# Will this change to a Trainium2 kernel pass its check?

The kernel runs 3 model parts in a row (pythia, gemma, granited) on the 8 cores of one Trainium2 chip. It is written with Tile and Bass and kept as a source tree under src/, which a build step joins into one file. The check builds it, runs it in the instruction-level simulator with the race detector on, and compares the outputs with a reference. The source before the change passes.

## The change

~~~diff
--- a/src/gemma/down.py
+++ b/src/gemma/down.py
@@ -6,38 +6,47 @@
 from src.gemma.config import COLS, D, NG, NT
 from src.gemma.consts import row_gain
 from src.gemma.oproj import my_share, scale, share
-from src.gemma.plan import allocate_down
+from src.gemma.plan import allocate_down, allocate_sums
 NEXT = 32
 STEP = 6
 ORDER = [(r, g, j) for some in (range(3), (3,)) for g in range(NG) for r in some for j in range(3)]
 def partial(k, t, half):
     return [(k.hid[t, g][:, r, j, :], k.w_down[9 * r + 3 * g + j][half]) for r, g, j in ORDER]
+def accumulated(k, t, half):
+    ps = k.bank("down", [P, COLS])
+    yield from accumulating(k.nc, ps[:], partial(k, t, half), range(STEP - 1, len(ORDER) - 1, STEP))
+    return ps
 def product(k, t):
     nc, send, z = k.nc, k.z_send[t % 2], k.zg[t % 2]
-    steps = range(STEP - 1, len(ORDER), STEP)
-    ps = k.bank("down", [P, COLS])
-    yield from accumulating(nc, ps[:], partial(k, t, 0), steps)
+    ps = yield from accumulated(k, t, 0)
     nc.scalar.copy(send[:], ps[:])
-    k.ex_out.to_mate(lambda rank: k.z_recv[t][:], lambda rank: send[:], k.z_recv[t])
-    ps = k.bank("down", [P, COLS])
-    yield from accumulating(nc, ps[:], partial(k, t, 1), steps)
+    k.ex_z.to_mate(lambda rank: k.z_recv[t][:], lambda rank: send[:], k.z_recv[t])
+    yield
+    ps = yield from accumulated(k, t, 1)
     nc.vector.tensor_tensor(out=z[:], in0=ps[:], in1=k.z_recv[t][:], op=ALU.add)
     my_share(k, t, "z", z[:])
     times(nc, z[:], z[:], k.g_m2[:])
+    yield
 def finish(k, t):
     add_scaled(k.nc, k.out_mine[t][:], k.zg[t % 2][:], scale(k, t, "z"), k.x1[:, t, :])
-    rows, mine, n = k.out_rows[t], k.out_mine[t], 0 if t else NEXT
-    if n:
-        k.ex_out.all_gather(row_halves(lambda rank, part: rows[part, rank, :], mine[0:n]), rows[0:n], n // 2)
-    k.ex_out.root(rows[n:P], mine[n:P], lambda rank: rows[n:P, rank, :])
+def to_all(k):
+    rows, mine = k.out_rows[0], k.out_mine[0][0:NEXT]
+    k.ex_rows.all_gather(row_halves(lambda rank, part: rows[part, rank, :], mine), rows[0:NEXT], NEXT // 2)
+def to_root(k, t):
+    n = 0 if t else NEXT
+    rows = k.out_rows[t][n:P]
+    k.ex_rows.root(rows, k.out_mine[t][n:P], lambda rank: rows[:, rank, :])
 def store_tile(k, t):
-    store(k, k.nc.sync, slice(P * t, P * t + P), slice(0, D), k.out_rows[t][:].rearrange("p r c -> p (r c)"))
+    store(k, k.nc.scalar, slice(P * t, P * t + P), slice(0, D), k.out_rows[t][:].rearrange("p r c -> p (r c)"))
 def next_rows(k):
     return k.out_rows[0][0:NEXT].rearrange("p r c -> p (r c)")[:, 0:2048]
+def open_sums(k):
+    allocate_sums(k)
+    row_gain(k, k.g_m2, 1)
+    k.ex_z = open_block(k, "gemma_z", [k.rows["z"], *k.z_recv], 2 * NT, 4)
 def begin(k):
-    k.map.free("xs")
-    k.g_m2 = row_gain(k, k.map.tile("xs", "g_m2", [P, COLS], F32), 1)
     allocate_down(k)
-    k.ex_out = open_block(k, "gemma_out", [k.rows["z"], *k.z_recv, *k.out_rows], 3 * NT + 1, 6)
     return [product(k, t) for t in range(NT)]
+def open_rows(k):
+    k.ex_rows = open_block(k, "gemma_rows", k.out_rows, NT + 1, 3)
 
--- a/src/gemma/oproj.py
+++ b/src/gemma/oproj.py
@@ -13,7 +13,7 @@
     nc.tensor.matmul(ps[:], k.tok[t]["mine"][:, i : i + 1], k.consts.ident32[:], start=True, stop=True)
     row = k.row[n][32 * t : 32 * t + 1, :]
     nc.scalar.copy(row, ps[:])
-    block = k.ex_out if n == "z" else k.ex_mix
+    block = k.ex_z if n == "z" else k.ex_mix
     block.everyone(k.rows[n][32 * t : 32 * t + 8, :], row, "R p q -> S (R p) q")
 def output_projection(k, t):
     y = k.bank("y", [P, COLS])
--- a/src/gemma/plan.py
+++ b/src/gemma/plan.py
@@ -77,11 +77,16 @@
     for t in tiles:
         for g in range(NG):
             k.hid[t, g] = k.map.tile(f"hid{t}", f"hid{t}{g}", [P, N_CORES // 2, 3, P])
+def allocate_sums(k):
+    m = k.map
+    m.free("xs")
+    k.g_m2 = m.tile("xs", "g_m2", [P, COLS], F32)
+    k.z_recv = [*m.tiles("zr", "z_recv", NT - 1, [P, COLS], F32), m.tile("xs", "z_recv_last", [P, COLS], F32)]
+    k.rows["z"] = m.tile("tok", "rows_z", [P, P], F32)
 def allocate_down(k):
     m = k.map
     k.out_rows = m.tiles("out", "out_rows", NT, [P, N_CORES, COLS])
     k.out_mine = m.tiles("mine", "out_mine", NT, [P, COLS])
     k.zg, k.z_send = (m.tiles("mine", name, 2, [P, COLS], F32) for name in ("zg", "z_send"))
-    k.z_recv = [*m.tiles("zr", "z_recv", NT - 1, [P, COLS], F32), m.tile("xs", "z_recv_last", [P, COLS], F32)]
-    k.row["z"], k.rows["z"] = m.tile("mine", "row_z", [P, P], F32), m.tile("mine", "rows_z", [P, P], F32)
+    k.row["z"] = m.tile("mine", "row_z", [P, P], F32)
 
--- a/src/granited/loads.py
+++ b/src/granited/loads.py
@@ -2,7 +2,7 @@
 from src.common.stream import Batches, Load, whole
 from src.granited.config import E, HID, KCH, LAYERS, OWN
 from src.granited.plan import place
-PLAN = (2, 3, 3, 1, 1, 1, 2, 5, 2, 3, 3, 3, 2, 2)
+PLAN = (2, 3, 3, 1, 1, 1, 1, 1, 5, 2, 6, 4, 1, 2)
 def tile(k, name, layer, shape):
     region = place(name, layer)
     k.map.free(region)
@@ -36,7 +36,7 @@
 def batches(k):
     units = [partial(kc, k, 0)]
     for l in range(LAYERS):
-        units += [partial(load, k, l) for load in (wkv, wq, vc, wo)]
+        units += [partial(load, k, l) for load in ((wq, vc, wo, wkv) if l else (wkv, wq, vc, wo))]
         units += [partial(wgu, k, l, quarter) for quarter in range(4)]
         units += [partial(wd, k, l, a) for a in range(2)]
         units += [partial(kc, k, l + 1)] * (l + 1 < LAYERS)
--- a/src/granited/plan.py
+++ b/src/granited/plan.py
@@ -6,7 +6,7 @@
 SLOTS = (
     (0, 1, 2, 3, 4, 5, 6, 0, 1, 2),
     (3, 7, 4, 5, 6, 0, 1, 2, 8, 9),
-    (10, 12, 13, 14, 11, 3, 7, 4, 5, 6),
+    (10, 12, 13, 14, 3, 7, 4, 5, 6, 0),
 )
 def place(name, layer):
     return f"s{SLOTS[layer][UNITS.index(name)]}"
--- a/src/schedule.py
+++ b/src/schedule.py
@@ -2,7 +2,7 @@
 from src.common.relay import Relay
 from src.gemma import loads as gemma_loads
 from src.gemma import plan as gemma_plan
-from src.gemma.down import begin as down_begin, finish, next_rows, store_tile
+from src.gemma.down import begin as down_begin, finish, next_rows, open_rows, open_sums, store_tile, to_all, to_root
 from src.gemma.gate_up import later_groups
 from src.gemma.heads import first_pair, first_tile, fold_gains, k_and_v, open_kv, second_pair
 from src.gemma.middle import first_group, late_attention
@@ -57,28 +57,36 @@
     k.loads, k.keys_relay = granited_loads.batches(k), Relay(k, "keys", ("pe", "dve", "act"))
     load_small(k)
     k.loads.advance()
-    later_groups(g, k.loads.advance)
+    def behind_second():
+        k.loads.advance()
+        open_sums(g)
+    later_groups(g, behind_second)
     k.loads.advance()
     (p0, p1, p2, p3), steps = down_begin(g), prepare(k)
+    run(p0, 6)
+    g.ex_hid.settle()
+    open_rows(g)
+    run(steps, 1)
     run(p0)
-    g.ex_hid.settle()
-    run(steps, 1)
-    run(p1, 2)
+    run(p1, 1)
     share(g, 0, "z")
-    run(p1, 4)
+    run(p1, 5)
     run(steps)
     finish(g, 0)
+    to_all(g)
     run(p1)
     take_input(k, next_rows(g))
     k.behind_send = {
         (0, "scores"): [lambda: share(g, 1, "z"), lambda: run(p2, 1)],
-        (0, "mix"): [lambda: run(p2, 4), lambda: finish(g, 1), lambda: run(p2, 1), lambda: store_tile(g, 0)],
-        (0, "x"): [lambda: run(p2)],
-        (0, "hid"): [lambda: run(p3, 1), lambda: share(g, 2, "z"), lambda: run(p3, 5), lambda: store_tile(g, 1)],
-        (0, "out"): [lambda: run(p3, 4), lambda: finish(g, 2), lambda: run(p3), k.loads.advance],
-        (1, "scores"): [lambda: share(g, 3, "z")],
-        (1, "mix"): [lambda: finish(g, 3), lambda: store_tile(g, 2)],
-        (1, "hid"): [lambda: store_tile(g, 3), g.ex_out.settle],
+        (0, "mix"): [lambda: to_root(g, 0), lambda: run(p2, 4), lambda: finish(g, 1), lambda: to_root(g, 1)],
+        (0, "x"): [lambda: run(p2), k.loads.advance],
+        (0, "hid"): [lambda: run(p3, 1), lambda: share(g, 2, "z"), lambda: run(p3, 5), lambda: store_tile(g, 0)],
+        (0, "out"): [lambda: run(p3), lambda: finish(g, 2), k.loads.advance],
+        (1, "scores"): [lambda: to_root(g, 2), lambda: share(g, 3, "z")],
+        (1, "mix"): [lambda: finish(g, 3), lambda: store_tile(g, 1)],
+        (1, "hid"): [lambda: store_tile(g, 2)],
+        (2, "scores"): [lambda: to_root(g, 3)],
+        (2, "hid"): [lambda: store_tile(g, 3), g.ex_z.settle, g.ex_rows.settle],
     }
     first_layer(k)
     return k
~~~

## Review

The diff moves the z sums, the row gathers and the granited loads, so memory and slot placement decide first. This call asks from the plan.py hunk where allocate_sums and allocate_down place their tiles and which regions those names stand for.

~~~text
$ cat -n src/gemma/plan.py | sed -n '1,80p'
1	from src.common.arena import Map
2	from src.common.base import F32, N_CORES, P
3	from src.common.layer import Layer
4	from src.gemma.config import COLS, D, HD, KD, NG, NT, T
5	def begin(program, ins, out):
6	    k = Layer(program, Map(program.arena, "gemma"), ins, out)
7	    m, k.w_down, k.hid = k.map, [], {}
8	    k.ga_raw = m.tile("first", "ga_raw", [P, KD])
9	    k.g2_raw = m.tile("first", "g2_raw", [1, 2, COLS])
10	    k.gm_raw = m.tile("first", "gm_raw", [P, 2])
11	    k.gr_raw = m.tile("first", "gr_raw", [16, 2])
12	    k.junk = m.tile("first", "junk", [P, COLS])
13	    k.sx, k.sx_eps, k.ra = (m.tile("first", name, [P, NT], F32) for name in ("sx", "sx_eps", "ra"))
14	    k.ga = m.tile("first", "ga", [P, KD], F32)
15	    k.xs = m.tile("xs", "xs", [P, NT, COLS])
16	    k.wq = m.tile("w_qkv", "wq", [P, KD, HD])
17	    k.wk = m.tile("w_qkv", "wk", [P, KD, P])
18	    k.wv = m.tile("w_qkv", "wv", [P, KD, P])
19	    k.wo = m.tile("wo", "wo", [P, 16, COLS])
20	    k.w_rest = {name: m.tile("wr", f"{name}_rest", [P, 2, k.ins[name].shape[1]]) for name in ("w_gate", "w_up")}
21	    k.w_all = {(name, 0): m.tile("w0", f"{name}0", [P, 16, 384]) for name in ("w_gate", "w_up")}
22	    return k
23	def allocate_attention(k):
24	    m = k.map
25	    k.xT = [m.tile(name, name, [P, KD, 256]) for name in ("xT0", "xT1")]
26	    k.k_raw = m.tiles("qkv", "k_raw", 2, [P, 2, 256])
27	    k.v = m.tiles("qkv", "v", 2, [P, 2, 2, P])
28	    k.kT = m.tiles("qkv", "kT", 2, [P, 2, 256])
29	    k.rot_raw = m.tile("qkv", "rot_raw", [P, 2, NT, P])
30	    k.cs = m.tile("qkv", "cs", [P, 3, T])
31	    k.rot = m.tile("qkv", "rot", [P, 2, NT, P])
32	    k.tmp_k = m.tiles("qkv", "tmp_k", 2, [P, 2, 256])
33	    k.tmp_q = m.tiles("qkv", "tmp_q", 2, [P, 2, P])
34	    k.q_raw = m.tiles("qkv", "q_raw", 2, [P, 2, P])
35	    k.k_mine = m.tiles("q", "k_mine", 2, [P, 256])
36	    k.v_mine = m.tiles("q", "v_mine", 2, [P, 2, P])
37	    k.qT = m.tiles("q", "qT", NT, [P, 2, P])
38	    k.mix = m.tiles("q", "mix", NT, [P, 2, P])
39	    k.mixT = m.tiles("mixT", "mixT", NT, [P, N_CORES, 2, P])
40	    k.junk_x = m.tile("att", "junk_x", [P, D])
41	    k.mask = m.tile("low", "mask", [P, 3, P])
42	    k.att = [
43	        {
44	            "th": m.tile("att", f"th{i}", [P, 384], F32),
45	            "p": m.tile("att", f"p{i}", [P, 384]),
46	            "pT": m.tile("att", f"pT{i}", [P, 384]),
47	            "st": m.tile("low", f"st{i}", [P, 8], F32),
48	        }
49	        for i in range(2)
50	    ]
51	    k.row = {n: m.tile("low", f"row_{n}", [P, P], F32) for n in "yx"}
52	    k.rows = {n: m.tile("low", f"rows_{n}", [P, P], F32) for n in "yx"}
53	    k.zeros = m.tile("low", "zeros", [P, 256])
54	def allocate_mlp(k):
55	    m = k.map
56	    k.g_a2 = m.tile("low", "g_a2", [P, COLS], F32)
57	    k.yg = m.tiles("yg", "yg", NT, [P, COLS], F32)
58	    both = [(m.tile("h2", f"h_main{t}", [P, 16, P]), m.tile("h2", f"h_rest{t}", [P, 2, P])) for t in range(NT)]
59	    k.h_main, k.h_rest = zip(*both)
60	    k.tok = [
61	        {
62	            "mine": m.tile("tok", f"mine{t}", [P, 8], F32),
63	            "r": m.tile("tok", f"r{t}", [P, 8], F32),
64	        }
65	        for t in range(NT)
66	    ]
67	    k.x1 = m.tile("x1", "x1", [P, NT, COLS])
68	    k.x1T = [(m.tile("x1T", f"x1T{t}", [P, 2, P]), m.tile("x1T", f"x1r{t}", [16, 2, P])) for t in range(NT)]
69	    k.r2 = m.tile("mlp", "r2", [P, NT, P], F32)
70	    k.diag = m.tile("low", "diag", [P, P], F32)
71	    gate = m.tile("mlp", "gate", [P, 3, P], F32)
72	    gelu, up = m.tiles("mlp", "gelu", 2, [P, 3, P]), m.tiles("mlp", "up", 1, [P, 3, P])
73	    up.append(m.tile("low", "up1", [P, 3, P]))
74	    k.gu = [{"gate": gate, "gelu": gelu[i], "up": up[i]} for i in range(2)]
75	    k.hid_mine = m.tiles("mlp", "hid_mine", 3, [P, 3, P])
76	def allocate_hidden(k, tiles):
77	    for t in tiles:
78	        for g in range(NG):
79	            k.hid[t, g] = k.map.tile(f"hid{t}", f"hid{t}{g}", [P, N_CORES // 2, 3, P])
80	def allocate_down(k):
~~~

The lines showed region names per tile, with tok holding mine and r and low holding the masks, but no offsets. Map is imported on line 1 from src/common/arena.py; src/common/plan.py may hold offsets likewise. This call asks where src/common/arena.py gets region bounds and what free does.

~~~text
$ cat -n src/common/arena.py | sed -n '1,80p'
1	from src.common.base import BF16, BYTES, F32
2	from src.common.plan import ALIGN, BANKS, REGIONS, check
3	BANK_BYTES = 2048
4	def tile_bytes(shape, dtype):
5	    size = BYTES[dtype]
6	    for n in shape[1:]:
7	        size *= n
8	    return (size + ALIGN - 1) // ALIGN * ALIGN
9	def by_slice(steps, tiles):
10	    return [(tile, i) for (a, b), tile in zip(steps, tiles) for i in range(b - a)]
11	class Arena:
12	    def __init__(self, sbuf, psum):
13	        check()
14	        self.sbuf, self.psum, self.made = sbuf, psum, 0
15	    def bank(self, n, shape, dtype=F32, name="ps"):
16	        self.made += 1
17	        return self.psum.tile(list(shape), dtype, name=f"{name}_{self.made}", offset=n * BANK_BYTES)
18	class Map:
19	    def __init__(self, arena, layer):
20	        self.arena, self.regions, self.banks = arena, REGIONS[layer], BANKS.get(layer, {})
21	        self.used, self.turns = dict.fromkeys(self.regions, 0), {}
22	        self.calls = dict.fromkeys(self.banks, 0)
23	    def _reserve(self, region, name, size):
24	        start, room = self.regions[region]
25	        at = self.used[region]
26	        assert at + size <= room, (region, name, at, size, room)
27	        self.used[region] = at + size
28	        return start + at
29	    def tile(self, region, name, shape, dtype=BF16):
30	        at = self._reserve(region, name, tile_bytes(shape, dtype))
31	        return self.arena.sbuf.tile(list(shape), dtype, name=name, offset=at)
32	    def tiles(self, region, name, n, shape, dtype=BF16):
33	        return [self.tile(region, f"{name}{i}", shape, dtype) for i in range(n)]
34	    def turn(self, region, name, shape, dtype=BF16, n=2):
35	        size = tile_bytes(shape, dtype)
36	        if (region, name) not in self.turns:
37	            self.turns[region, name] = [self._reserve(region, name, n * size), size, 0]
38	        at, room, count = ring = self.turns[region, name]
39	        assert size <= room, (region, name, size, room)
40	        ring[2] += 1
41	        return self.arena.sbuf.tile(list(shape), dtype, name=name, offset=at + count % n * room)
42	    def free(self, *regions):
43	        for region in regions:
44	            self.used[region] = 0
45	            for key in [k for k in self.turns if k[0] == region]:
46	                del self.turns[key]
47	    def bank(self, use, shape, dtype=F32):
48	        banks = self.banks[use]
49	        n = banks[self.calls[use] % len(banks)]
50	        self.calls[use] += 1
51	        return self.arena.bank(n, shape, dtype, use)
~~~

The arena lines answered it: offsets come from REGIONS and banks from BANKS in src/common/plan.py, and free resets a region's used count and drops its turns. This call asks for the start and size of xs, zr, tok, mine, out and the granited slots, and the bank lists.

~~~text
$ cat -n src/common/plan.py | sed -n '1,80p'
1	SBUF_BYTES = 212480
2	ALIGN = 32
3	def stack(at, **sizes):
4	    out = {}
5	    for name, size in sizes.items():
6	        assert size % ALIGN == 0, (name, size)
7	        out[name] = (at, size)
8	        at += size
9	    assert at <= SBUF_BYTES, (out, at)
10	    return out
11	REGIONS = {
12	    "shared": stack(210688, shared=1792),
13	    "pythia": {
14	        **stack(0, wup=51200, hmT=20480, head=89600),
15	        **stack(161280, att=28960, hid=10240, mix=3072, early=4480, late=2656),
16	        **stack(0, res=10560, part0=5120),
17	        **stack(16384, y=20480),
18	        **stack(64512, part1=5120, spare=4096),
19	        **stack(94720, dn=66560, recv=20480, sum=7680),
20	    },
21	    "gemma": {
22	        **stack(36864, w_qkv=18432, xT0=9216, xT1=9216, wo=9216, wr=9216, w0=24576, qkv=18432, mixT=16384, q=8192),
23	        **stack(184320, low=5920, att=12384),
24	        **stack(159744, h2=18432, yg=4608),
25	        **stack(0, w1=24576),
26	        **stack(135168, w2=24576),
27	        **stack(36864, hid0=9216, hid1=9216, hid2=9216, hid3=9216),
28	        **stack(190240, x1T=4096, mlp=8288, tok=928, first=2176, xs=2304, x1=2656),
29	        **stack(24576, down1=12288),
30	        **stack(159744, out=18432),
31	        **stack(82944, mine=9216),
32	        **stack(112896, zr=3840),
33	    },
34	    "granited": {
35	        **stack(116736, kv_raw=4096, kv=4096, s0=8192, small=2048),
36	        **stack(0, s1=8192, s2=8192, s3=8192),
37	        **stack(135168, s4=8192, s5=8192, s6=8192),
38	        **stack(36864, act=6144, xm=2048),
39	        **stack(46080, gain=2048, recv2=3968, xt=1024),
40	        **stack(55296, s7=8192),
41	        **stack(64512, s8=8192),
42	        **stack(24576, s9=8192, rows=4096),
43	        **stack(73728, s10=8192, s11=8192),
44	        **stack(92160, s12=8192, s13=8192, s14=8192),
45	        **stack(178176, recv=6144, const=18304),
46	        **stack(184320, gain_rows=4096),
47	    },
48	}
49	LIVE = (
50	    "pythia: wup hmT head att hid mix early late",
51	    "pythia: wup hmT dn att hid mix early late",
52	    "pythia: res part0 y part1 spare dn recv sum hid mix late, gemma: w_qkv wo wr first",
53	    "pythia: res part0 y part1 spare recv sum late, gemma: w_qkv first xT0 wo wr w0 qkv mixT q att xs",
54	    "pythia: y, gemma: w_qkv first xT0 xT1 h2 wo wr w0 qkv mixT q low att xs",
55	    "gemma: w_qkv first xT1 h2 yg wo wr w0 qkv mixT q low att tok xs x1",
56	    "gemma: w1 hid0 hid1 hid2 hid3 h2 yg wo wr w0 mixT low x1T mlp tok first xs x1",
57	    "gemma: w1 down1 hid0 hid1 hid2 hid3 h2 wo wr w0 w2 low x1T mlp tok first xs x1, granited: kv_raw kv s0 small,"
58	    "shared: shared",
59	    "gemma: down1 hid0 hid1 hid2 hid3 wo w0 out mine tok first xs x1,"
60	    "granited: kv_raw kv s0 small s1 s2 s3 s4 s5 s6 const recv",
61	    "gemma: down1 hid1 hid2 hid3 wo zr out mine tok first xs x1,"
62	    "granited: kv_raw kv s0 small s1 s2 s3 s4 s5 s6 const recv act xm",
63	    "gemma: down1 hid2 hid3 wo zr out mine tok first xs x1,"
64	    "granited: kv_raw kv s0 small s1 s2 s3 s4 s5 s6 const recv act xm gain recv2 xt",
65	    "gemma: down1 hid3 wo zr out mine tok first xs x1,"
66	    "granited: kv_raw kv s0 small s1 s2 s3 s4 s5 s6 s7 const recv act xm gain recv2 xt",
67	    "gemma: out mine tok first xs x1, granited: kv_raw kv s0 small s1 s2 s3 s4 s5 s6 s7 s8 s9 s10 s12 s13 s14 const"
68	    " recv act xm gain recv2 xt, shared: shared",
69	    "granited: kv_raw kv s0 small s1 s2 s3 s4 s5 s6 s7 s8 s9 rows s10 s11 s12 s13 s14 const recv act xm gain recv2 xt",
70	)
71	BANKS = {
72	    "pythia": {
73	        "warm": (3,), "ga": (6,), "rot": (2,), "norm": (4, 5, 6, 7), "norm3": (6, 7, 6), "qkv": (0, 1, 2, 3, 4, 5),
74	        "qkt": (0, 1, 5, 6), "scores": (2,), "probs": (3,), "values": (7,), "mix": (6,), "bup": (6,),
75	        "up": (4, 5, 0, 1), "down": (0, 1, 2, 3), "sums": (4, 5),
76	    },
77	    "gemma": {
78	        "xT": (0, 1, 6), "k": (2,), "v": (3,), "rot": (7,), "q": (4, 5),
79	        "scores": (2, 7, 6, 6), "probs": (3, 1, 1, 1), "mix": (3, 7, 7, 7),
80	        "gain": (0, 2), "warm": (4, 5, 5, 5), "row": (*9 * (1,), 0, 0, 0), "y": (2, 3), "mean_y": (0,), "mean_x": (6,), "x1T": (0, 7),
~~~

The lines of src/common/plan.py answered it, but for the rest of the bank lists. The slot hunk in src/granited/plan.py needs its users too. This call asks which units the slots hold, from which slot a unit starts, and what the old and new slot orders share.

~~~text
$ cat -n src/schedule.py | sed -n '1,80p'
1	from src.common.order import run
2	from src.common.relay import Relay
3	from src.gemma import loads as gemma_loads
4	from src.gemma import plan as gemma_plan
5	from src.gemma.down import begin as down_begin, finish, next_rows, store_tile
6	from src.gemma.gate_up import later_groups
7	from src.gemma.heads import first_pair, first_tile, fold_gains, k_and_v, open_kv, second_pair
8	from src.gemma.middle import first_group, late_attention
9	from src.gemma.oproj import share
10	from src.granited import loads as granited_loads
11	from src.granited import plan as granited_plan
12	from src.granited.config import LAYERS
13	from src.granited.consts import load_small
14	from src.granited.layers import first_layer, layer, prepare, take_input
15	from src.pythia import loads as pythia_loads
16	from src.pythia import plan as pythia_plan
17	from src.pythia.down import down as pythia_down
18	from src.pythia.head import head
19	from src.pythia.second import second
20	from src.pythia.up import up_beside_attention, up_rest
21	def pythia_stages(program, ins, out):
22	    k = pythia_plan.begin(program, ins, out)
23	    k.loads = pythia_loads.batches(k)
24	    k.loads.advance()
25	    head(k)
26	    second(k)
27	    k.loads.advance()
28	    up_beside_attention(k)
29	    up_rest(k)
30	    return k
31	def pythia_to_gemma(program, p, ins, out):
32	    parts = pythia_down(p)
33	    run(parts, 1)
34	    k = gemma_plan.begin(program, ins, out)
35	    k.loads = gemma_loads.batches(k)
36	    k.loads.advance()
37	    p.beside = fold_gains(k)
38	    run(parts, 1)
39	    k.x = p.y
40	    gemma_plan.allocate_attention(k)
41	    k.loads.advance()
42	    open_kv(k)
43	    first_tile(k)
44	    run(parts, 1)
45	    k.loads.advance(p.last_sum)
46	    run(parts)
47	    first_pair(k)
48	    k_and_v(k)
49	    p.sums.settle()
50	    return k
51	def gemma_stages(k):
52	    second_pair(k)
53	    late_attention(k)
54	    first_group(k)
55	def gemma_to_granited(program, g, ins, out):
56	    k = granited_plan.begin(program, ins, out)
57	    k.loads, k.keys_relay = granited_loads.batches(k), Relay(k, "keys", ("pe", "dve", "act"))
58	    load_small(k)
59	    k.loads.advance()
60	    later_groups(g, k.loads.advance)
61	    k.loads.advance()
62	    (p0, p1, p2, p3), steps = down_begin(g), prepare(k)
63	    run(p0)
64	    g.ex_hid.settle()
65	    run(steps, 1)
66	    run(p1, 2)
67	    share(g, 0, "z")
68	    run(p1, 4)
69	    run(steps)
70	    finish(g, 0)
71	    run(p1)
72	    take_input(k, next_rows(g))
73	    k.behind_send = {
74	        (0, "scores"): [lambda: share(g, 1, "z"), lambda: run(p2, 1)],
75	        (0, "mix"): [lambda: run(p2, 4), lambda: finish(g, 1), lambda: run(p2, 1), lambda: store_tile(g, 0)],
76	        (0, "x"): [lambda: run(p2)],
77	        (0, "hid"): [lambda: run(p3, 1), lambda: share(g, 2, "z"), lambda: run(p3, 5), lambda: store_tile(g, 1)],
78	        (0, "out"): [lambda: run(p3, 4), lambda: finish(g, 2), lambda: run(p3), k.loads.advance],
79	        (1, "scores"): [lambda: share(g, 3, "z")],
80	        (1, "mix"): [lambda: finish(g, 3), lambda: store_tile(g, 2)],
~~~

The two listings show that zr is 112896 to 116736, which lies inside w0 at 92160 to 116736, and that slots s0 to s14 have fixed bytes; src/schedule.py lines 60 to 80 give part of the order, and which unit a slot holds stays unseen. This call asks which weights src/gemma/gate_up.py reads around the advance hook that now opens the sums.

~~~text
$ cat -n src/gemma/gate_up.py | sed -n '1,80p'
1	from src.common.base import P
2	from src.common.exchange import row_halves
3	from src.common.matmul import accumulate
4	from src.common.relay import Relay
5	from src.common.vector import gelu, times
6	from src.gemma.config import NT
7	NAMES = ("w_gate", "w_up")
8	BUFFERS = 5
9	class Unit:
10	    def __init__(self, k, g, t, n, use):
11	        self.k, self.g, self.t, self.b = k, g, t, k.gu[n % 2]
12	        self.ps = {name: k.bank(use, [P, 3, P]) for name in NAMES}
13	        self.r2 = k.r2[:, t : t + 1, :].to_broadcast([P, 3, P])
14	        self.h = k.hid_mine[n % BUFFERS]
15	    def matmuls(self, name, j):
16	        k, g, t = self.k, self.g, self.t
17	        main, rest, f = k.w_all[name, g][:, :, P * j : P * j + P], k.w_rest[name], P * (3 * g + j)
18	        pairs = [(main[:, c, :], k.h_main[t][:, c, :]) for c in range(16)]
19	        pairs += [(rest[:, c, f : f + P], k.h_rest[t][:, c, :]) for c in range(2)]
20	        return accumulate(k.nc, self.ps[name][:, j, :], pairs)
21	    def gate(self):
22	        return times(self.k.nc, self.b["gate"][:], self.ps["w_gate"][:], self.r2)
23	    def gelu(self):
24	        return gelu(self.k.nc, self.b["gelu"][:], self.b["gate"][:])
25	    def up(self):
26	        return times(self.k.nc, self.b["up"][:], self.ps["w_up"][:], self.r2)
27	    def product(self):
28	        return times(self.k.nc, self.h[:], self.b["gelu"][:], self.b["up"][:])
29	def gate_up(k, g, t, n):
30	    unit = Unit(k, g, t, n, "unit")
31	    for j in range(3):
32	        for name in NAMES:
33	            unit.matmuls(name, j)
34	        yield
35	    unit.gate()
36	    unit.gelu()
37	    unit.up()
38	    unit.product()
39	def gate_up_relay(k, g, t, n):
40	    relay = k.gu_relay
41	    unit = Unit(k, g, t, n, "unit_relay")
42	    with relay.section(f"gate_up{n}"):
43	        full = []
44	        for name in NAMES:
45	            for j in range(3):
46	                last = unit.matmuls(name, j)
47	            full.append(relay.signal("pe", last))
48	        relay.finished(full[1], [*(k.w_all[name, g] for name in NAMES), *k.w_rest.values(), k.h_main[t], k.h_rest[t]])
49	        relay.wait("dve", full[0])
50	        gate = relay.signal("dve", unit.gate())
51	        relay.finished(gate, [unit.ps["w_gate"]])
52	        relay.wait("act", gate)
53	        gelu = relay.signal("act", unit.gelu())
54	        relay.finished(gelu, [unit.b["gate"]])
55	        relay.wait("dve", full[1])
56	        up = relay.signal("dve", unit.up())
57	        relay.finished(up, [unit.ps["w_up"], k.r2])
58	        relay.wait("dve", gelu)
59	        relay.wait("dve", up)
60	        relay.finished(relay.signal("dve", unit.product()), [unit.b["gelu"], unit.b["up"], unit.h])
61	def send_hidden(k, g, t, n):
62	    hid = k.hid[t, g]
63	    k.ex_hid.to_half(row_halves(lambda rank, rows: hid[rows, rank % 4], k.hid_mine[n % BUFFERS]), hid, 32, n)
64	def later_groups(k, behind):
65	    k.gu_relay = Relay(k, "gate_up", ("pe", "dve", "act"))
66	    k.loads.advance()
67	    n = NT
68	    for g in (1, 2):
69	        for t in range(NT):
70	            if n >= BUFFERS:
71	                k.ex_hid.release(k.hid_mine[n % BUFFERS])
72	            gate_up_relay(k, g, t, n)
73	            send_hidden(k, g, t, n)
74	            n += 1
75	        if g == 1:
76	            behind()
~~~

The layout lines gave bytes per slot. From the hunks in src/granited/loads.py, this call asks how each batch of PLAN is cut from the units, and where a weight's tile and wait are made, so that old and new batches can be lined up with their advance calls.

~~~text
$ cat -n src/granited/loads.py | sed -n '1,50p'
1	from functools import partial
2	from src.common.stream import Batches, Load, whole
3	from src.granited.config import E, HID, KCH, LAYERS, OWN
4	from src.granited.plan import place
5	PLAN = (2, 3, 3, 1, 1, 1, 2, 5, 2, 3, 3, 3, 2, 2)
6	def tile(k, name, layer, shape):
7	    region = place(name, layer)
8	    k.map.free(region)
9	    out = k.streamed[name, layer] = k.map.tile(region, f"{name}_{layer}", [128] + shape)
10	    return out
11	def of(k, layer, *names):
12	    return [k.streamed[name, layer] for name in names]
13	def rows(k, name, l):
14	    return k.ins[name][l].rearrange("(p c) n -> p c n", c=KCH)
15	def wq(k, l):
16	    return [whole(tile(k, "wq", l, [KCH, 256]), rows(k, "w_q", l))]
17	def wkv(k, l):
18	    for name in ("wk", "wv"):
19	        k.streamed[name, l] = k.map.turn("kv_raw", name, [128, KCH, E], n=1)
20	    return [whole(k.streamed[name, l], rows(k, "w_" + name[1], l)) for name in ("wk", "wv")]
21	def kc(k, l):
22	    src = k.ins["k_past"][l].rearrange("b o (q s) e -> (b o q) s e", q=4)
23	    out = tile(k, "kc", l, [64 * E])
24	    return [Load([out], [(out[:].rearrange("p (s e) -> p s e", e=E), src)])]
25	def vc(k, l):
26	    src = k.ins["v_past"][l].rearrange("(b1 b2) o (p c) e -> (b2 o p) b1 (c e)", b2=2, c=4)
27	    return [whole(tile(k, "vc", l, [16, 4 * E]), src)]
28	def wo(k, l):
29	    return [whole(tile(k, "wo", l, [KCH, OWN]), k.ins["w_o"][l].rearrange("(c p) n -> p c n", p=128))]
30	def wgu(k, l, quarter):
31	    out, chunks = tile(k, f"wgu{quarter}", l, [2, 4, HID]), slice(4 * quarter, 4 * quarter + 4)
32	    return [Load([out], [(out[:, i], rows(k, name, l)[:, chunks, :]) for i, name in enumerate(("w_gate", "w_up"))])]
33	def wd(k, l, a):
34	    src = k.ins["w_down"][l].rearrange("(a p c) n -> a p c n", a=2, c=KCH)
35	    return [whole(tile(k, f"wd{a}", l, [KCH, OWN]), src[a])]
36	def batches(k):
37	    units = [partial(kc, k, 0)]
38	    for l in range(LAYERS):
39	        units += [partial(load, k, l) for load in (wkv, wq, vc, wo)]
40	        units += [partial(wgu, k, l, quarter) for quarter in range(4)]
41	        units += [partial(wd, k, l, a) for a in range(2)]
42	        units += [partial(kc, k, l + 1)] * (l + 1 < LAYERS)
43	    return Batches(k.stream, "granited", units, PLAN)
~~~

The lines of src/granited/loads.py take a unit's slot from place. This call asks, from the names in the diff, where advance, UNITS, open_block, ex_out, row_gain, wkv, k.wkv and the layer hooks stand in src, so that each advance can be put in program order.

~~~text
$ grep -rnE 'advance|UNITS|open_block\(|ex_out|row_gain|"xs"|k\.xs|w_wkv|\.wkv|\.wq\b|behind_send|"down"|LAYERS|def accumulating' src
src/pythia/sums.py:18:    k.sums = open_block(k, "pythia_sums", [g.recv for g in k.groups] + k.y, 2 * len(k.groups), 6)
src/pythia/down.py:22:    banks = [k.bank("down", [P, CW]) for _ in range(2)]
src/pythia/down.py:32:    k.down_relay, k.beside = Relay(k, "down", ("pe", "act")), {}
src/pythia/attention.py:55:    k.rest_block = open_block(k, "pythia_rest", [k.mixR], 1, 1)
src/schedule.py:12:from src.granited.config import LAYERS
src/schedule.py:24:    k.loads.advance()
src/schedule.py:27:    k.loads.advance()
src/schedule.py:36:    k.loads.advance()
src/schedule.py:41:    k.loads.advance()
src/schedule.py:45:    k.loads.advance(p.last_sum)
src/schedule.py:59:    k.loads.advance()
src/schedule.py:60:    later_groups(g, k.loads.advance)
src/schedule.py:61:    k.loads.advance()
src/schedule.py:73:    k.behind_send = {
src/schedule.py:78:        (0, "out"): [lambda: run(p3, 4), lambda: finish(g, 2), lambda: run(p3), k.loads.advance],
src/schedule.py:81:        (1, "hid"): [lambda: store_tile(g, 3), g.ex_out.settle],
src/schedule.py:90:    for n in range(1, LAYERS):
src/gemma/down.py:7:from src.gemma.consts import row_gain
src/gemma/down.py:18:    ps = k.bank("down", [P, COLS])
src/gemma/down.py:21:    k.ex_out.to_mate(lambda rank: k.z_recv[t][:], lambda rank: send[:], k.z_recv[t])
src/gemma/down.py:22:    ps = k.bank("down", [P, COLS])
src/gemma/down.py:31:        k.ex_out.all_gather(row_halves(lambda rank, part: rows[part, rank, :], mine[0:n]), rows[0:n], n // 2)
src/gemma/down.py:32:    k.ex_out.root(rows[n:P], mine[n:P], lambda rank: rows[n:P, rank, :])
src/gemma/down.py:38:    k.map.free("xs")
src/gemma/down.py:39:    k.g_m2 = row_gain(k, k.map.tile("xs", "g_m2", [P, COLS], F32), 1)
src/gemma/down.py:41:    k.ex_out = open_block(k, "gemma_out", [k.rows["z"], *k.z_recv, *k.out_rows], 3 * NT + 1, 6)
src/gemma/consts.py:12:def row_gain(k, out, i):
src/gemma/plan.py:15:    k.xs = m.tile("xs", "xs", [P, NT, COLS])
src/gemma/plan.py:16:    k.wq = m.tile("w_qkv", "wq", [P, KD, HD])
src/gemma/plan.py:85:    k.z_recv = [*m.tiles("zr", "z_recv", NT - 1, [P, COLS], F32), m.tile("xs", "z_recv_last", [P, COLS], F32)]
src/gemma/middle.py:43:    k.ex_hid = open_block(k, "gemma_hid", list(k.hid.values()), 12, 5)
src/gemma/middle.py:67:    k.loads.advance(k.last_x1T)
src/gemma/loads.py:9:    return [whole(k.ga_raw, k.ins["g_a"].rearrange("(p k) -> p k", p=P)), *k_and_v, in_steps(k.wq, rows("w_q"), 6)]
src/gemma/qkv.py:55:        pairs = [(k.wq[:, c, P * h : P * h + P], k.xT[t // 2][:, c, cols]) for c in range(KD)]
src/gemma/heads.py:8:from src.gemma.consts import make_mask, one_plus, row_gain
src/gemma/heads.py:16:        3: lambda: fold_gain(k, k.wq),
src/gemma/heads.py:19:    k.ex_kv = open_block(k, "gemma_kv", [*k.k_raw, *k.v], 4, 4)
src/gemma/heads.py:29:        own_columns(k, k.xs[:, t, :], k.x[t], COLS)
src/gemma/heads.py:73:    k.ex_mix = open_block(k, "gemma_mix", [*k.mixT, *k.rows.values()], 12, 6)
src/gemma/heads.py:90:    k.ex_h = open_block(k, "gemma_h", [*k.h_main, *k.h_rest], 8, 4)
(79 lines in all)
~~~

The lines showed relay units reading w_all for g 1 and 2 in later_groups, with the hook after g 1. row_gain now sits inside that loop, so banks decide. From the grep line src/gemma/down.py:39 this call asks for the rest of BANKS, which give gain, row, unit_relay and down.

~~~text
$ cat -n src/common/plan.py | sed -n '77,125p'
77	    "gemma": {
78	        "xT": (0, 1, 6), "k": (2,), "v": (3,), "rot": (7,), "q": (4, 5),
79	        "scores": (2, 7, 6, 6), "probs": (3, 1, 1, 1), "mix": (3, 7, 7, 7),
80	        "gain": (0, 2), "warm": (4, 5, 5, 5), "row": (*9 * (1,), 0, 0, 0), "y": (2, 3), "mean_y": (0,), "mean_x": (6,), "x1T": (0, 7),
81	        "r2": (6,), "unit": (4, 5, 2, 3), "unit_relay": (2, 3, 4, 5, 0, 1), "mean_z": (4,),
82	        "down": (6, 7, 6, 7, 5, 0, 5, 0),
83	    },
84	    "granited": {"s": (6,), "kt": (5, 0, 5, 0, 6, 7, 6, 7, 5, 0, 5, 0), "mm": (1, 2, 3), "small": (4,)},
85	}
86	def check():
87	    for line in LIVE:
88	        used = []
89	        for part in line.split(","):
90	            layer, names = part.strip().split(":")
91	            used += [(*REGIONS[layer][name], f"{layer} {name}") for name in names.split()]
92	        used.sort()
93	        for (a, size, one), (b, _, other) in zip(used, used[1:]):
94	            assert a + size <= b, f"{one} overlaps {other}: {line}"
~~~

The same lines left the weights of the down product and the stages unseen. This call asks, from the names down1, w0 and w_down, what src/gemma/loads.py sets there.

~~~text
$ grep -rnE . src/gemma/loads.py
1:from functools import partial
2:from concourse import bass
3:from src.common.base import N_CORES, P
4:from src.common.stream import Batches, Load, in_steps, whole
5:from src.gemma.config import COLS
6:def projections(k):
7:    rows = lambda name: k.ins[name].rearrange("(p k) c -> p k c", p=P)
8:    k_and_v = [in_steps(k.wk, rows("w_k"), 6), in_steps(k.wv, rows("w_v"), 6)]
9:    return [whole(k.ga_raw, k.ins["g_a"].rearrange("(p k) -> p k", p=P)), *k_and_v, in_steps(k.wq, rows("w_q"), 6)]
10:def tables(k):
11:    parts = [(k.rot_raw[:, i, :, :], k.ins[n].rearrange("(t p) e -> p t e", p=P)) for i, n in enumerate(("cos", "sin"))]
12:    return [Load([k.rot_raw], parts)]
13:def small_gains(k):
14:    rows = [(k.g2_raw[:, i, :], k.ins[n].rearrange("(o c) -> o c", o=1)) for i, n in enumerate(("g_a2", "g_m2"))]
15:    main, rest = k.ins["g_m"][0:256], k.ins["g_m"][256:288]
16:    return [
17:        Load([k.g2_raw], rows),
18:        whole(k.gm_raw, main.rearrange("(p j) -> p j", j=2)),
19:        whole(k.gr_raw, rest.rearrange("(i j) -> i j", j=2)),
20:    ]
21:def output_weights(k):
22:    return [in_steps(k.wo, k.ins["w_o"].rearrange("(k p) c -> p k c", p=P), 2)]
23:def rest(k, name):
24:    w, pieces = k.w_rest[name], []
25:    for r in range(N_CORES):
26:        rows = k.ins[name][COLS * r + 256 : COLS * (r + 1), :].rearrange("(i j) c -> i j c", j=2)
27:        pieces.append((w[16 * r : 16 * r + 16, :, :], rows))
28:    return [Load([w], pieces)]
29:def main_rows(k, name, g, step):
30:    if (name, g) not in k.w_all:
31:        k.w_all[name, g] = k.map.tile(f"w{g}", f"{name}{g}", [P, 16, 384])
32:    w, cols = k.w_all[name, g], slice(384 * g, 384 * (g + 1))
33:    dst = w[:].rearrange("p (R j) c -> p R j c", j=2)
34:    src = k.ins[name].rearrange("(R q) c -> R q c", q=COLS)[:, 0:256, cols].rearrange("R (p j) c -> p R j c", j=2)
35:    pieces = [(r, j) for r in range(0, N_CORES, step) for j in range(2)]
36:    return [Load([w], [(dst[:, r : r + step, j, :], src[:, r : r + step, j, :]) for r, j in pieces])]
37:def down(k, region, count):
38:    k.map.free(region)
39:    rows, loads = k.ins["w_down"].rearrange("(n i p) c -> n p i c", p=P, i=2), []
40:    own = (k.rank(k.nc.sync) & 1) * COLS
(53 lines in all)
~~~

The hooks in src/schedule.py name scores, mix, x, hid and out. The wkv load moved behind wo for later layers, so its readers and its advance matter. This call asks where src/granited/attention.py reads wk, wv and the hooks, and in what order.

~~~text
$ cat -n src/granited/attention.py | sed -n '45,124p'
45	    ps, ms = qkv_matmuls(k, xg, wq, wkv, lambda: mean_square(k, parts, c["ones"][:]))
46	    r = rstd(k, ms)
47	    qkv = act(k, "qkv", [128, 3, BATCH])
48	    s.copy(qkv[:], ps[:])
49	    s.preload_act_table(ACTF.Exp)
50	    rot, rot_k = rotate(k, qkv)
51	    if l == 0:
52	        k.loads.advance(k.last_rotated)
53	    v.tensor_mul(
54	        c["qx"][:, 0 : 32 * BATCH].rearrange("p (b f) -> p b f", f=32)[:, :, 0:GRP],
55	        rot[:].rearrange("p g b -> p b g"), r[:].unsqueeze(2).to_broadcast([128, BATCH, GRP]),
56	    )
57	    v.tensor_mul(c["kt"][:, :, 128:129], rot_k[:].unsqueeze(2), r[:].unsqueeze(2))
58	    return qkv, r
59	def new_values(k, qkv, r):
60	    vrep = act(k, "vrep", [128, BATCH, GRP])
61	    spread = lambda t: t.unsqueeze(2).to_broadcast([64, BATCH, GRP])
62	    k.nc.gpsimd.tensor_mul(vrep[64:128], spread(qkv[64:128, 2, :]), spread(r[64:128, :]))
63	    vx = k.bank("small", [128, E], BF16)
64	    k.nc.tensor.transpose(vx[:], vrep[64:128].rearrange("p b g -> p (b g)"), k.consts.ident[64:128, 64:128])
65	    return vx
66	def spread_probs(k, p):
67	    v, s, t, ident, ptx = k.nc.vector, k.nc.scalar, k.nc.tensor, k.consts.ident, k.const["ptx"]
68	    blocks = ptx[:, :, 0 : 16 * 32].rearrange("p a (b f) -> p a b f", f=32)
69	    for cc in range(2):
70	        pt = k.bank("mm", [128, 2, 128], BF16)
71	        for h in range(2):
72	            for b2 in range(2):
73	                t.transpose(pt[64 * b2 : 64 * b2 + 64, h, :], p[:, cc, 64 * h : 64 * h + 64], ident[:])
74	        src = pt[:].rearrange("p h (b x g) -> p h b x g", x=2, g=GRP)
75	        even = v.tensor_copy(blocks[0:64, 2 * cc : 2 * cc + 2, :, 0:4], src[0:64, :, :, 0])
76	        odd = s.copy(blocks[64:128, 2 * cc : 2 * cc + 2, :, 4:8], src[64:128, :, :, 1])
77	        apart(k.tc, odd, even, "one PSUM bank, but different quadrants")
78	def value_matmuls(k, vc):
79	    ptx, mix = k.const["ptx"], k.bank("mm", [128, E])
80	    for cc in range(2):
81	        for h in range(2):
82	            for i in range(4):
83	                for j in range(4):
84	                    b1, c4 = 4 * j + i, 2 * h + cc
85	                    lo = 32 * b1 - 8 * i
86	                    probs, values = ptx[:, 2 * cc + h, lo : lo + 32], vc[:, b1, E * c4 : E * c4 + E]
87	                    first, last = (cc, h, i) == (0, 0, 0), (cc, h, i) == (1, 1, 3)
88	                    blockwise(k.nc, mix[32 * j : 32 * j + 32, :], probs, values, first, last)
89	    return mix
90	def attention(k, l, xt, gain, wkv):
91	    v, s, t = k.nc.vector, k.nc.scalar, k.nc.tensor
92	    qkv, r = projections(k, l, xt, gain, wkv)
93	    s_ps = scores(k)
94	    vx = new_values(k, qkv, r)
95	    behind(k, l, "scores")
96	    bias, sums, pn, tot, rinv, pr = (small(k, name, 1) for name in ("bias", "sums", "pn", "tot", "rinv", "pr"))
97	    row_shift(k.nc, bias[:], s_ps[:, :, 0:129])
98	    p = act(k, "p", [128, 2, 128])
99	    exp_rows(k.nc, p[:], s_ps[:, :, 0:128], bias[:], total=sums[:])
100	    exp_rows(k.nc, pn[:], s_ps[:, 0, 128:129], bias[:])
101	    spread_probs(k, p)
102	    v.tensor_add(tot[:], sums[:], pn[:])
103	    v.reciprocal(rinv[:], tot[:])
104	    v.tensor_mul(pr[:], pn[:], rinv[:])
105	    vxp = act(k, "vxp", [128, E], F32)
106	    v.tensor_scalar(out=vxp[:], in0=vx[:], scalar1=pr[:], scalar2=None, op0=ALU.mult)
107	    s.preload_act_table(ACTF.Sqrt)
108	    mix = value_matmuls(k, *of(k, l, "vc"))
109	    mixn = act(k, "mixn", [128, E])
110	    add_scaled(k.nc, mixn[:], mix[:], rinv[:], vxp[:])
111	    mt = k.bank("mm", [64, 128], BF16)
112	    gate = t.transpose(mt[:], mixn[:], k.consts.ident[:])
113	    send = k.map.turn("act", "mix_send", [64, 2, 2 * BATCH])
114	    by_group = mt[:].rearrange("p (b g1 g0) -> p g0 g1 b", g1=2, g0=2)
115	    v.tensor_copy(send[:].rearrange("p g0 (g1 b) -> p g0 g1 b", g1=2), by_group)
116	    k.loads.advance(gate)
117	    mg = k.recv["mg", l % 2]
118	    k.ex.all_gather(lambda rank: [(mg[64 * g0 : 64 * g0 + 64, rank, :], send[:, g0, :]) for g0 in range(2)], mg, 32)
119	    return mg
~~~

The lines showed advance once after rotation in layer 0 and once per layer at the mix transpose, and down cuts w_down into a region given by its caller. The diff adds an advance behind (0, x). This call asks which advance calls and waits src/granited/layers.py holds, and where wkv is read.

~~~text
$ cat -n src/granited/layers.py | sed -n '1,80p'
1	from src.common.base import ACTF
2	from src.common.exchange import open_block
3	from src.common.handover import own_columns
4	from src.granited.attention import attention, behind
5	from src.granited.config import LAYERS, OWN
6	from src.granited.consts import (
7	    build_early, build_late, build_patterns, build_rotations, gain_tile, transpose_rows, zero_backgrounds,
8	)
9	from src.granited.keys import BLOCKS, join_kv, key_blocks
10	from src.granited.mlp import down, mlp
11	from src.granited.residual import add_and_gather, finish, open_output, project_out, transpose_own
12	def prepare(k):
13	    build_early(k)
14	    build_patterns(k)
15	    zero_backgrounds(k)
16	    k.gains = transpose_rows(k, k.gain_rows[:], "const", "gains")
17	    build_rotations(k)
18	    build_late(k)
19	    yield
20	    key_blocks(k, 0, BLOCKS[:2])
21	    key_blocks(k, 0, BLOCKS[2:])
22	    k.loads.advance()
23	    k.wkv = join_kv(k, 0)
24	def take_input(k, x):
25	    k.gain_a = gain_tile(k, "g_a", 0)
26	    k.ex = open_block(k, "granited", list(k.recv.values()), 4 * LAYERS - 1, 2)
27	    k.nc.scalar.preload_act_table(ACTF.Sqrt)
28	    k.xt = transpose_rows(k, x, "xt", "xt_in")
29	    own_columns(k, k.own[:], x, OWN)
30	def first_layer(k):
31	    mg = attention(k, 0, k.xt, k.gain_a, k.wkv)
32	    k.xr = transpose_own(k)
33	    behind_attention(k, 0, mg)
34	def layer(k, l):
35	    gain = gain_tile(k, "g_a", l)
36	    wkv = join_kv(k, l)
37	    behind_attention(k, l, attention(k, l, k.xt, gain, wkv))
38	def behind_attention(k, l, mg):
39	    behind(k, l, "mix")
40	    gain = gain_tile(k, "g_m", l)
41	    ps = project_out(k, l, mg)
42	    k.xr = add_and_gather(k, ps, k.xr, k.recv["xm", l % 2])
43	    behind(k, l, "x")
44	    if l == LAYERS - 1:
45	        open_output(k)
46	    hg = mlp(k, l, k.recv["xm", l % 2], gain)
47	    behind(k, l, "hid")
48	    if l + 1 < LAYERS:
49	        key_blocks(k, l + 1, BLOCKS[:2])
50	    ps = down(k, l, hg)
51	    if l + 1 < LAYERS:
52	        k.xt = k.recv["xa", l % 2]
53	        k.xr = add_and_gather(k, ps, k.xr, k.xt)
54	        behind(k, l, "out")
55	        key_blocks(k, l + 1, BLOCKS[2:])
56	    else:
57	        finish(k, ps, k.xr)
~~~

These lines showed an advance in prepare at line 22 and kc of the next layer read after (0, hid), with other advance calls not shown. Still open: what an advance does past the fourteen batches, and how open_block's slot count reuses semaphores in ex_z and ex_rows. Do src/common lines show both?

~~~text
$ grep -rnE 'def advance|batches|steps\[|next\(|def open_block|def settle|def root|def everyone|def to_mate| % |self\.n |self\.n\]|sems|slots|self\.count|self\.sent|pending' src/common
src/common/arena.py:41:        return self.arena.sbuf.tile(list(shape), dtype, name=name, offset=at + count % n * room)
src/common/arena.py:49:        n = banks[self.calls[use] % len(banks)]
src/common/stream.py:15:        self.sems = [tc.alloc_semaphore(f"load{i}") for i in range(SEMS)]
src/common/stream.py:22:                self.at = (n + 1) % SEMS
src/common/stream.py:24:                issued.append((self.sems[n], count[n], part))
src/common/stream.py:39:    def advance(self, after=None):
src/common/relay.py:7:        self.sems = {e: k.tc.alloc_semaphore(f"{name}_{e}") for e in engines}
src/common/relay.py:10:        self.counts, self.done = dict.fromkeys(self.sems, 0), {}
src/common/relay.py:13:            for engine in self.sems:
src/common/relay.py:14:                if self.counts[engine]:
src/common/relay.py:15:                    self.finished((self.sems[engine], self.counts[engine]), [])
src/common/relay.py:17:        ins.then_inc(self.sems[engine], 1)
src/common/relay.py:18:        self.counts[engine] += 1
src/common/relay.py:19:        return self.sems[engine], self.counts[engine]
src/common/relay.py:28:            ps = banks[n % len(banks)]
src/common/relay.py:36:            relay.finished(out[n], [banks[n % len(banks)]])
src/common/order.py:10:            next(steps)
src/common/routes.py:7:        rank, first = arm.logical % N_CORES, arm.logical - arm.logical % N_CORES
src/common/plan.py:6:        assert size % ALIGN == 0, (name, size)
src/common/exchange.py:8:def open_block(k, name, outs, arrivals, lanes):
src/common/exchange.py:16:        self.block = tc.collective(replica_groups=GROUP, shared_outs=[o[:] for o in outs], sems=n, stream=name)
src/common/exchange.py:18:        slots = list(self.cc.sems)[n - arrivals - lanes :]
src/common/exchange.py:19:        self.arrivals, self.lanes = slots[:arrivals], slots[arrivals:]
src/common/exchange.py:34:    def settle_oldest(self):
src/common/exchange.py:41:    def settle(self, keep=0):
src/common/exchange.py:60:    def everyone(self, dst, src, pattern):
src/common/exchange.py:76:    def to_mate(self, dst, src, landing):
src/common/exchange.py:78:    def pair(self, slots, src, landing):
src/common/exchange.py:80:        self.direct(lambda rank, chip: [(to, mask, slots[rank & 1], src) for to, mask in two(rank)], landing)
src/common/exchange.py:87:    def root(self, dst, src, slot):
~~~

The lines showed that open_block takes arrivals and lanes as separate slots; they did not show what advance does past batch fourteen, nor the body of settle_oldest. Both stay open. Does the changed kernel pass the check?

## Verdict

1. The change splits gemma_out into gemma_z, opened between groups 1 and 2, and gemma_rows, defers root sends, and recuts the granited loads.
2. Memory: zr (112896) lies in w0 (92160 to 116736), whose gate weights belong to group 0; later_groups runs groups 1 and 2. tok holds 256 + 512 = 768 of 928 bytes. xs readers were not all read.
3. Arrivals: exchange.py:18-19 cuts them apart from lanes. gemma_z has 4 mate sends and 4 shares against 8; gemma_rows has 1 gather and 4 roots against 5. Lane reuse stays open, as settle_oldest was not read.
4. Steps: a half yields 5 times, then once after the send, so run(p, 6) sends. finish(0) follows share 0, and p2 ends before share 2.
5. Banks: gain's second turn is bank 2, shared with relay units; relay.finished on the unit tiles likely orders it. The down, row and small turns keep their order.
6. Loads: PLAN sums to 33 for 33 units. The batch behind (0, x) likely brings kc1 or wq1; s7 lies on hid2, read by p2, which ends just before. s3 to s7 and s0 in layer 2 replace layer 1 slots likely read by then. wo2 in s14 overlaps z_recv, read by p0, p1 and p2 earlier.
7. The extra advance weighs most and is open; it is likely harmless. The kernel likely passes.

Forecast: passes.

## The check

~~~text
tile_stack_pythia_gemma_granited.py: 50 modules, 2543 lines
Relative error of output 0 in the simulator: 3.905e-03
Relative error of output 1 in the simulator: 6.814e-03
Relative error of output 2 in the simulator: 7.996e-03
1 passed
~~~

## What the pass rests on

The check passed, with relative errors up to 7.996e-03, which leaves open which order carries it. The batch that lands in s7 over hid2 depends on the position of each advance. This call asks for every loads.advance in src/granited.

~~~text
$ grep -rnE 'advance\(|UNITS =' src/granited
src/granited/layers.py:22:    k.loads.advance()
src/granited/mlp.py:36:    k.loads.advance(gate)
src/granited/mlp.py:52:        k.loads.advance(last)
src/granited/plan.py:5:UNITS = ("kc", "wq", "vc", "wo", "wgu0", "wgu1", "wgu2", "wgu3", "wd0", "wd1")
src/granited/attention.py:52:        k.loads.advance(k.last_rotated)
src/granited/attention.py:116:    k.loads.advance(gate)
src/granited/residual.py:20:    k.loads.advance(last)
~~~

The passed check leaves the load machinery unread, and an earlier grep pointed to advance at src/common/stream.py line 39. This call asks what advance does past the last batch and whether a load waits for the earlier readers of its bytes.

~~~text
$ cat -n src/common/stream.py | sed -n '1,60p'
1	from typing import Any, NamedTuple
2	from src.common.order import after as order_after
3	SEMS = 24
4	class Load(NamedTuple):
5	    tiles: Any
6	    parts: Any
7	def whole(tile, source):
8	    return Load([tile], [(tile[:], source)])
9	def in_steps(tile, source, step):
10	    n = tile.shape[1]
11	    return Load([tile], [(tile[:, i : i + step], source[:, i : i + step]) for i in range(0, n, step)])
12	class Stream:
13	    def __init__(self, tc):
14	        self.tc, self.nc = tc, tc.nc
15	        self.sems = [tc.alloc_semaphore(f"load{i}") for i in range(SEMS)]
16	        self.at = 0
17	    def section(self, name, loads, after=None):
18	        done, issued, count = {}, [], [0] * SEMS
19	        for load in loads:
20	            for part in load.parts:
21	                n = self.at
22	                self.at = (n + 1) % SEMS
23	                count[n] += 16
24	                issued.append((self.sems[n], count[n], part))
25	                done.setdefault(issued[-1][:2], []).extend(tile[:] for tile in load.tiles)
26	        with self.tc.tile_critical(name=name, done=done) as section:
27	            if after is not None:
28	                order_after(self.tc, section, after, "a section of the stream", sync=True)
29	            for i, (sem, value, (dst, src)) in enumerate(issued):
30	                if i >= SEMS:
31	                    self.nc.sync.wait_ge(*issued[i - SEMS][:2])
32	                self.nc.sync.dma_start(out=dst, in_=src).then_inc(sem, 16)
33	    def beside(self, queue, dst, src):
34	        queue.dma_start(out=dst, in_=src)
35	class Batches:
36	    def __init__(self, stream, name, units, plan):
37	        self.stream, self.name, self.units = stream, name, list(units)
38	        self.plan, self.made = list(plan), 0
39	    def advance(self, after=None):
40	        n = self.plan.pop(0) if self.plan else 0
41	        loads = [load for unit in self.units[:n] for load in unit()]
42	        del self.units[:n]
43	        self.made += 1
44	        if loads:
45	            self.stream.section(f"{self.name}{self.made}", loads, after)
~~~

An earlier grep pointed to settle_oldest at src/common/exchange.py line 34, and lane reuse stayed open. This call asks how arrivals and lanes are taken and awaited there, and what a send past the declared arrivals would meet.

~~~text
$ cat -n src/common/exchange.py | sed -n '1,80p'
1	import concourse.bass as bass
2	from src.common.base import GROUP, N_CORES
3	from src.common.routes import BY_XOR, TO_ROOT, arms, engines, route
4	RING = 59
5	class Exchange:
6	    def __init__(self, tc):
7	        self.tc, self.blocks = tc, []
8	def open_block(k, name, outs, arrivals, lanes):
9	    blocks = k.exchange.blocks
10	    blocks.append(Block(k.exchange.tc, name, outs, arrivals, lanes, first=not blocks))
11	    return blocks[-1]
12	class Block:
13	    def __init__(self, tc, name, outs, arrivals, lanes, first):
14	        self.tc = tc
15	        n = RING if first else arrivals + lanes
16	        self.block = tc.collective(replica_groups=GROUP, shared_outs=[o[:] for o in outs], sems=n, stream=name)
17	        self.cc = self.block.__enter__()
18	        slots = list(self.cc.sems)[n - arrivals - lanes :]
19	        self.arrivals, self.lanes = slots[:arrivals], slots[arrivals:]
20	        self.unread = []
21	        self.expected = {}
22	    def arrival(self):
23	        sem = self.arrivals.pop(0)
24	        self.expected[id(sem)] = 0
25	        return sem
26	    def landed(self, sem, acquire):
27	        return self.cc.wait_inc(sem, self.expected.pop(id(sem)), acquire=[a[:] for a in acquire])
28	    def _lane(self):
29	        lane = self.lanes.pop(0)
30	        self.lanes.append(lane)
31	        while any(u[0] is lane for u in self.unread):
32	            self.settle_oldest()
33	        return lane
34	    def settle_oldest(self):
35	        lane = self.unread[0][0]
36	        mine = [u for u in self.unread if u[0] is lane]
37	        self.unread = [u for u in self.unread if u[0] is not lane]
38	        count = sum(u[1] for u in mine)
39	        sources = [source for u in mine for source in u[2]]
40	        self.cc.wait_inc(lane, count, acquire_for_writing=sources, block_collective=True)
41	    def settle(self, keep=0):
42	        while len(self.unread) > keep:
43	            self.settle_oldest()
44	    def release(self, tile):
45	        while any(source.tensor.name == tile[:].tensor.name for u in self.unread for source in u[2]):
46	            self.settle_oldest()
47	    def _sent(self, lane, count, sources):
48	        if self.block is not None:
49	            self.block.__exit__(None, None, None)
50	            self.block = None
51	        self.unread.append((lane, count, sources))
52	    def broadcast(self, dst, src, to=None, **pattern):
53	        arrived, lane = to or self.arrivals.pop(0), self._lane()
54	        inc = self.cc.remote_dma_broadcast_einops(dst, src, remote_sem=arrived, local_sem=lane, **pattern)
55	        self._sent(lane, self.tc.nc.gpsimd.remote_dma_broadcast_local_sem_inc, [src])
56	        if to is None:
57	            self.cc.wait_inc(arrived, inc, acquire=[dst])
58	        else:
59	            self.expected[id(to)] += inc
60	    def everyone(self, dst, src, pattern):
61	        self.broadcast(dst, src, repeat=pattern)
62	    def direct(self, sends, landing, packets=None):
63	        arrived, lane = self.arrivals.pop(0), self._lane()
64	        due, sent = [], set()
65	        for rank, chip in arms(self.tc):
66	            due = due or arriving(sends, chip)
67	            mine = [(route(chip[rank], chip[to], mask), chip[to], dst, src) for to, mask, dst, src in sends(rank, chip)]
68	            self.cc.remote_dma_fused([transfer(*one, arrived, packets) for one in mine], local_sem=lane)
69	            sent.add(sum(engines(mask) for mask, *_ in mine))
70	            if len(set(due)) > 1 and due[rank]:
71	                self.cc.wait_inc(arrived, due[rank], acquire=[landing[:]])
72	        (count,) = sent
73	        self._sent(lane, count, [src for *_, src in mine])
74	        if len(set(due)) == 1:
75	            self.cc.wait_inc(arrived, due[0], acquire=[landing[:]])
76	    def to_mate(self, dst, src, landing):
77	        self.direct(lambda rank, chip: [(rank ^ 1, None, dst(rank), src(rank))], landing)
78	    def pair(self, slots, src, landing):
79	        two = lambda rank: ((rank ^ 1, 0x00FF), (rank, 0xFF00))
80	        self.direct(lambda rank, chip: [(to, mask, slots[rank & 1], src) for to, mask in two(rank)], landing)
~~~

advance is harmless past the last batch (stream.py:40-44), and the eighth advance, behind (0, x), brings wq of layer 1 into s7 over hid2. Nothing in exchange.py settles that. This call asks what Tile does with a tile placed over another that is still to be read.

~~~text
$ grep -rnE 'overlap|tile slot|offset=|released? (when|by|once|after|at)' docs
(library or docs, not printed)
~~~

The grep pointed to the tile offsets section of 02-tile.md, lines 48 to 65, which says waits are added against tiles written earlier. This call asks what a read of the older tile meets once the newer tile over its bytes has been written.

~~~text
$ cat -n docs/trainium-docs/programming-models/02-tile.md | sed -n '46,66p'
(library or docs, not printed)
~~~

The documentation lines answered, for tiles placed with offset=, that the first write of a tile is held back until the last use of the tiles written before it on those bytes. Does moving the last reads of hid3 behind down of layer 1 close a cycle that the build refuses?

The change rests on run(p3) ending behind (0, out), before the batch of six that brings wd0 of layer 1 into s8 (64512) over hid3 (64512 to 73728). By 02-tile.md, the first write of a tile placed with offset= is held back until the last use of the tiles written before it on those bytes. With the rest of p3 moved behind (1, out), that load should wait for matmuls that stand after down of layer 1, while down itself needs the load: a cycle. share(3) and finish(3) move along, so their order stays.

~~~diff
--- a/src/schedule.py
+++ b/src/schedule.py
@@ -81,9 +81,10 @@
         (0, "mix"): [lambda: to_root(g, 0), lambda: run(p2, 4), lambda: finish(g, 1), lambda: to_root(g, 1)],
         (0, "x"): [lambda: run(p2), k.loads.advance],
         (0, "hid"): [lambda: run(p3, 1), lambda: share(g, 2, "z"), lambda: run(p3, 5), lambda: store_tile(g, 0)],
-        (0, "out"): [lambda: run(p3), lambda: finish(g, 2), k.loads.advance],
-        (1, "scores"): [lambda: to_root(g, 2), lambda: share(g, 3, "z")],
-        (1, "mix"): [lambda: finish(g, 3), lambda: store_tile(g, 1)],
+        (0, "out"): [lambda: finish(g, 2), k.loads.advance],
+        (1, "scores"): [lambda: to_root(g, 2)],
+        (1, "mix"): [lambda: store_tile(g, 1)],
+        (1, "out"): [lambda: run(p3), lambda: share(g, 3, "z"), lambda: finish(g, 3)],
         (1, "hid"): [lambda: store_tile(g, 2)],
         (2, "scores"): [lambda: to_root(g, 3)],
         (2, "hid"): [lambda: store_tile(g, 3), g.ex_z.settle, g.ex_rows.settle],
~~~

Deadlock at the build: Tile's scheduler likely reports the load of wd0_1, or the down matmuls of layer 1, waiting on the release of a hid3 tile, and no core runs.

~~~text
tile_stack_pythia_gemma_granited.py: 50 modules, 2544 lines
E   concourse.bass_interp.DeadlockException: Deadlock detected!
E   Tile wd0_1_14497 (needed by I-17625, InstRemoteWaitInc from src/common/stream.py:26) is waiting for a slot of tag 'offset=64512 bytes=8192 bufs=1 align_bytes=32' of pool 'sbuf' (bufs=1); live tiles on the bytes of that tag's free slots: hid30_8611, hid31_8612, hid32_8613.
E   If tiles on the same bytes must be live at the same time, give one of them other bytes, for example with offset= or a larger ring window.
Core 0 deadlocked waiting for tile slot wd0_1_14497 (space=SB, bytes=1048576, tag=Some("offset=64512 bytes=8192 bufs=1 align_bytes=32_sbuf_95")) in I-17625
(cores stuck: [0]; every core's waits and its program are in check.log)
1 failed
~~~

## Why

In src/schedule.py, run(p3) behind (0, "out") ends the product that reads the hid3 tiles before the advance that loads wd0 of layer 1 into s8, at offset 64512 on the same bytes. The changed kernel passed with this order. With the rest of p3, share 3 and finish 3 moved behind (1, "out"), the last hid3 reads stood after the down product that needs wd0_1, and Tile's scheduler refused the build: wd0_1 waited for a slot on which hid30, hid31 and hid32 were live. The runs do not isolate the split into gemma_z and gemma_rows, the place of z_recv, the other slots or the lanes. In these runs, the kernel held with the last hid3 reads before the load of wd0_1 in program order, and failed at the build with them after down of layer 1.

Read before the verdict: src/gemma/plan.py:1-80, src/common/arena.py:1-80, src/common/plan.py:1-80, src/schedule.py:1-80, src/gemma/gate_up.py:1-80, src/granited/loads.py:1-50, src/common/plan.py:77-125, src/granited/attention.py:45-124, src/granited/layers.py:1-80.
